# Will this change to a Trainium2 kernel pass its check?

The kernel runs 4 model parts in a row (deberta, vae, musicgen, opt350) on the 8 cores of one Trainium2 chip. It is written with Tile and Bass and kept as a source tree under src/, which a build step joins into one file. The check builds it, runs it in the instruction-level simulator with the race detector on, and compares the outputs with a reference. The source before the change passes.

## The change

~~~diff
--- a/src/common/arena.py
+++ b/src/common/arena.py
@@ -3,6 +3,7 @@
 BF, F32 = mybir.dt.bfloat16, mybir.dt.float32
 SIZE = 212_800
 SCRATCH = SIZE - 640
+SPARE = SIZE - 128
 BANK = 512
 PARTS = (0, 3, 6)
 class Psum:
@@ -17,7 +18,7 @@
         ends = (*PARTS[1:], 8)
         self.parts = [stack.enter_context(self.nc.psum_tensor(f"psum{a}", [128, (b - a) * BANK], F32)) for a, b in zip(PARTS, ends)]
         self.psum = Psum()
-        self.scratch = iter([self.place(f"scratch{i}", [1, 1], F32, SCRATCH + 32 * i) for i in range(20)])
+        self.scratch = iter([self.place(f"scratch{i}", [1, 1], F32, SCRATCH + 32 * i) for i in range(16)])
     def place(self, name, shape, dtype, offset):
         width = mybir.dt.size(dtype) if hasattr(mybir.dt, "size") else {BF: 2, F32: 4}[dtype]
         for n in shape[1:]:
--- a/src/common/params.py
+++ b/src/common/params.py
@@ -1,29 +1,32 @@
-from src.common.arena import BF, F32
+from src.common.arena import BF, F32, SPARE
 class Params:
-    def __init__(self, k, layer, vectors, offset, stream):
+    def __init__(self, k, layer, vectors, offset, stream, wide=()):
         self.k = k
         self.first, rows, pieces = {}, 0, []
-        for name, vec in vectors:
+        for name, vec in (v for v in vectors if v[0] not in wide):
             self.first[name] = rows
-            n = vec.shape[0]
-            full, part = divmod(n, 128)
-            if full:
-                pieces.append((slice(rows, rows + full), 128, vec[0:full * 128].rearrange("(a b) -> a b", b=128)))
-            if part:
-                pieces.append((slice(rows + full, rows + full + 1), part, vec[full * 128:n].unsqueeze(0)))
-            rows += full + (part > 0)
+            n = vec.shape[0] // 128
+            pieces.append((slice(rows, rows + n), vec.rearrange("(a b) -> a b", b=128)))
+            rows += n
         assert rows <= 128
-        self.rows = rows
-        self.raw = k.arena.place(f"{layer}_rows", [rows, 128], BF, offset)
-        self.cols = k.arena.place(f"{layer}_cols", [128, rows], F32, offset + 256)
-        if any(width < 128 for _, width, _ in pieces):
-            k.nc.vector.memset(self.raw[:], 0.0)
-        stream.load(self.raw, *((self.raw[at, 0:width], source) for at, width, source in pieces))
+        self.rows, self.wide = rows, len(wide) * 8
+        self.first |= {name: rows + 8 * i for i, name in enumerate(wide)}
+        self.cols = k.arena.place(f"{layer}_cols", [128, rows + self.wide], F32, offset + 256)
+        if rows:
+            self.raw = k.arena.place(f"{layer}_rows", [rows, 128], BF, offset)
+            stream.load(self.raw, *((self.raw[at, :], source) for at, source in pieces))
+        if wide:
+            self.raw_wide = k.arena.place(f"{layer}_wide", [128, len(wide), 8], BF, SPARE if rows else offset)
+            named = dict(vectors)
+            stream.load(self.raw_wide, *((self.raw_wide[:, i, :], named[name].rearrange("(p a) -> p a", a=8)) for i, name in enumerate(wide)))
     def turn(self, bank):
         k = self.k
-        ps = k.arena.bank_bf(bank)[:, 0:self.rows]
-        k.nc.tensor.transpose(ps, self.raw[:], k.consts.eye[0:self.rows, 0:self.rows])
-        k.nc.vector.tensor_copy(self.cols[:], ps)
+        if self.rows:
+            ps = k.arena.bank_bf(bank)[:, 0:self.rows]
+            k.nc.tensor.transpose(ps, self.raw[:], k.consts.eye[0:self.rows, 0:self.rows])
+            k.nc.vector.tensor_copy(self.cols[:, 0:self.rows], ps)
+        if self.wide:
+            k.nc.vector.tensor_copy(self.cols[:, self.rows:], self.raw_wide[:].rearrange("p n a -> p (n a)"))
     def col(self, name, i=0, p0=0, p1=128):
         c = self.first[name] + i
         return self.cols[p0:p1, c:c + 1]
--- a/src/common/rows.py
+++ b/src/common/rows.py
@@ -18,8 +18,6 @@
     dve.after(act, act.up(nc.scalar.activation(r, r, ACT.Exp, scale=-0.5)))
     free = then() if then else None
     centred = lambda x, xn: dve.up(nc.vector.tensor_scalar(xn, x, mean, r, ALU.subtract, ALU.mult))
-    if len(parts) == 1:
-        return [(dve, centred(*parts[0]))] * 2
     if then:
         first = centred(*parts[0])
         dve.after(*free)
@@ -27,16 +25,15 @@
     act.after(dve, dve.up(nc.vector.scalar_tensor_tensor(shift, mean, -1.0, r, ALU.mult, ALU.mult)))
     x, xn = parts[1]
     return [(dve, centred(*parts[0])), (act, act.up(nc.scalar.activation(xn, x, ACT.Identity, bias=shift, scale=r)))]
-def turn(k, s, xn, hT, gain, bias, ready, banks, same=False):
+def turn(k, s, xn, hT, gain, bias, ready, banks):
     nc, t, steps = k.nc, xn.shape[0], {}
     ranges = (range(SPLIT), range(SPLIT, 8))
     views = [k.arena.bank_bf(b)[:, 0:len(r) * t].rearrange("p (a t) -> p a t", t=t) for b, r in zip(banks, ranges)]
+    for step in ready:
+        s.pe.after(*step)
     for part, blocks in enumerate(ranges):
         for a in blocks:
-            if a in (0, 4):
-                s.pe.after(*ready[a // 4])
-            c = 128 * (a % 4 if same else a)
-            mm = nc.tensor.transpose(views[part][:, a - blocks[0], :], xn[:, c:c + 128], k.consts.eye[0:t, 0:t])
+            mm = nc.tensor.transpose(views[part][:, a - blocks[0], :], xn[:, a:1024:8], k.consts.eye[0:t, 0:t])
         s.pe.up(mm)
     for part, (e, blocks) in enumerate(zip((s.dve, s.act), ranges)):
         e.after(s.pe, s.pe.n - 1 + part)
--- a/src/common/stream.py
+++ b/src/common/stream.py
@@ -10,7 +10,6 @@
                 self.engine.dma_start(out=out, in_=in_).then_inc(sem, 16)
     def hold(self, tensor):
         self.engine.keepalive_nop([self.engine.lower_ap(tensor)])
-    def rows(self, tensor, source, first=0):
-        blocks = source.shape[0] // 128
-        self.load(tensor, (tensor[:, first:first + blocks, :], source.rearrange("(a p) c -> p a c", p=128)))
+    def rows(self, tensor, source, wide=False):
+        self.load(tensor, (tensor[:], source.rearrange("(p a) c -> p a c" if wide else "(a p) c -> p a c", p=128)))
 
--- a/src/musicgen/attention.py
+++ b/src/musicgen/attention.py
@@ -54,8 +54,8 @@
     banks = [k.arena.bank(n) for n in range(2)]
     parts = [(x, m.xn[:, 512 * n:512 * n + 512]) for n, x in enumerate(banks)]
     return turned(k, s, m, which, rows.normalize(k, s, list(zip(banks, ready)), parts, m.small, then, between))
-def turned(k, s, m, which, parts, same=False):
-    return rows.turn(k, s, m.xn, m.hT, k.mp.span("g_" + which, KB), k.mp.span("b_" + which, KB), parts, (2, 3), same)
+def turned(k, s, m, which, parts):
+    return rows.turn(k, s, m.xn, m.hT, k.mp.span("g_" + which, KB), k.mp.span("b_" + which, KB), parts, (2, 3))
 def finish(k, s, m, pe, dve, act):
     s.pe.last(m.xn, m.hT, k.consts.eye, k.arena.psum, *pe)
     s.dve.last(m.xn, m.hT, m.small, k.mp.cols, k.arena.psum, *dve)
@@ -66,13 +66,13 @@
         for n in range(2):
             nc.tensor.matmul(k.arena.bank(n), k.consts.eye[:], source[:], start=True, stop=True)
         keep_warm(k, 7, 6)
-        parts = rows.normalize(k, s, [(source[:], None)], [(source[:], m.xn[:, 0:512])], m.small)
-        ready = turned(k, s, m, "a", parts, same=True)
+        parts = rows.normalize(k, s, [(source[:], None)], [(source[:], m.xn[:, 512 * n:512 * n + 512]) for n in range(2)], m.small)
+        ready = turned(k, s, m, "a", parts)
         kept = list(project(k, s, m, ready, ((4, "q", m.qT, False), (5, "k", m.kT, False), (6, "v", m.v, True))))
         attend(k, s, m, m.kT, m.v, m.mix[0], True, kept)
         s.pe.last(source, m.xn, m.hT, k.consts.eye, k.arena.psum, m.w["q"], m.w["k"], m.w["v"], m.qT, m.kT, m.v, m.p, m.pT)
         s.dve.last(source, m.xn, m.hT, m.small, k.mp.cols, k.arena.psum, m.qT, m.v, m.s, m.p, m.pT, m.soft, k.consts.all32)
-        s.act.last(m.hT, m.small, k.mp.cols, k.consts.eps, k.arena.psum, m.kT, m.s, m.p, m.soft)
+        s.act.last(source, m.xn, m.hT, m.small, k.mp.cols, k.consts.eps, k.arena.psum, m.kT, m.s, m.p, m.soft)
 def to_memory(k, m):
     with k.sections.open("m_cross") as s:
         keep_warm(k, 7, 4)
--- a/src/musicgen/layer.py
+++ b/src/musicgen/layer.py
@@ -5,7 +5,7 @@
         if n == "mem":
             k.stream.load(m.mem, (m.mem[:], k.ins["musicgen_mem"][:, :]))
         else:
-            k.stream.rows(m.w[n], k.ins["musicgen_w_" + n][:, :])
+            k.stream.rows(m.w[n], k.ins["musicgen_w_" + n][:, :], n in ("q", "k", "v", "cq", "ck", "cv", "up"))
 def run(k, m, source, xT, homes, beside):
     with Exchange(k, [m.got[0][:], m.got[1][:], m.got_tail[:], m.got_rows[:], *(h[0] for h in homes)], 4 + len(homes)) as x:
         attention.to_itself(k, m, source)
--- a/src/musicgen/memory.py
+++ b/src/musicgen/memory.py
@@ -1,11 +1,11 @@
 from src.common.gemm import accumulate
-from src.musicgen.config import MB, T
+from src.musicgen.config import MB, MEM, T
 def keys_and_values(k, m):
     nc = k.nc
     with k.sections.open("m_memory") as s:
         ps = k.arena.bank_bf(4)[:, 0:MB * T].rearrange("p (a t) -> p a t", t=T)
         for a in range(MB):
-            mm = nc.tensor.transpose(ps[:, a, :], m.mem[:, 128 * a:128 * a + 128], k.consts.eye[:])
+            mm = nc.tensor.transpose(ps[:, a, :], m.mem[:, a:MEM:MB], k.consts.eye[:])
         s.dve.after(s.pe, s.pe.up(mm))
         s.pe.after(s.dve, s.dve.up(nc.vector.tensor_copy(m.memT[:], ps)))
         out = k.arena.bank(5)
--- a/src/musicgen/mlp.py
+++ b/src/musicgen/mlp.py
@@ -3,7 +3,7 @@
 from src.common.gemm import accumulate
 from src.common.warm import keep_warm
 from src.musicgen.attention import normed, project_out
-from src.musicgen.config import HB, KB, T, TAIL
+from src.musicgen.config import DIM, HB, KB, T, TAIL
 ALU, ACT = mybir.AluOpType, mybir.ActivationFunctionType
 def turned_tail(bank):
     return bank[:, 0:KB * TAIL].rearrange("p (a t) -> p a t", t=TAIL)
@@ -14,15 +14,14 @@
         keep_warm(k, 7, 12)
         steps = project_out(k, s, m.got[1], m.w["co"], 4)
         kept = lambda n: act.up(nc.scalar.copy(m.x[:, 512 * n:512 * n + 512], bank(n)))
-        def turn_tail(blocks):
-            for a in blocks:
-                out = turned_tail(bank(5))[:, a, :]
-                mm = nc.tensor.matmul(out, m.x[:, 128 * a:128 * a + 128], k.consts.eye32[:, T - TAIL:T], start=a == 0, stop=False, skip_group_check=True)
-            return mm
+        def turn_tail(h):
+            for a in range(KB):
+                out = turned_tail(bank(5))[64 * h:64 * h + 64, a, :]
+                nc.tensor.matmul(out, m.x[:, 512 * h + a:512 * h + 512:KB], k.consts.eye32[:, T - TAIL:T], start=a == 0, stop=False, skip_group_check=True)
         def first_half():
             act.after(dve)
             pe.after(act, kept(0))
-            turn_tail(range(4))
+            turn_tail(0)
             keep_warm(k, 7, 4)
         def beside():
             copied.append((act, kept(1)))
@@ -38,11 +37,11 @@
                 mm = nc.tensor.matmul(hidden[:, b, :], w, m.hT[:, a, :], start=a + b == 0, stop=a == KB - 1, skip_group_check=True)
         act.after(pe, pe.up(mm))
         pe.after(*copied[0])
-        turn_tail(range(4, 8))
+        turn_tail(1)
         pe.after(act, act.up(nc.scalar.activation(m.hid[:], hidden, ACT.Gelu_apprx_tanh)))
         tail = turned_tail(bank(6))
         for a in range(KB):
-            mm = accumulate(nc, tail[:, a, :], [(m.w["down"][:, b, 128 * a:128 * a + 128], m.hid[:, b, T - TAIL:T]) for b in range(HB)])
+            mm = accumulate(nc, tail[:, a, :], [(m.w["down"][:, b, a:DIM:KB], m.hid[:, b, T - TAIL:T]) for b in range(HB)])
         dve.after(pe, pe.up(mm))
         dve.up(nc.vector.tensor_copy(m.tail[:], tail))
         dve.last(m.tail)
--- a/src/opt350/config.py
+++ b/src/opt350/config.py
@@ -2,6 +2,7 @@
 KB, HB = DIM // 128, HID // 128
 SCALE = 0.125
 VECTORS = ("b_q", "b_k", "b_v", "b_o", "g_a", "b_a", "b_up", "b_down", "g_m", "b_m")
+WIDE = ("b_o", "g_a", "b_a", "b_down", "g_m", "b_m")
 CORES = ("core_a", "core_b", "hbm")
 SPEC = {f"opt350_w_{n}": (None, CORES) for n in ("q", "k", "v", "up")}
 SPEC |= {f"opt350_b_{n}": (CORES,) for n in ("q", "k", "v", "up")}
--- a/src/opt350/layer.py
+++ b/src/opt350/layer.py
@@ -9,7 +9,7 @@
         elif n == "o":
             k.stream.load(o.w["o"], (o.w["o"][:], k.ins["opt350_w_o"][:, :]))
         else:
-            k.stream.rows(o.w[n], k.ins["opt350_w_" + n][:, :])
+            k.stream.rows(o.w[n], k.ins["opt350_w_" + n][:, :], n != "down")
 def run(k, o, prepare_ride, ride, store):
     flat = [part[:].rearrange("p a t -> p (a t)") for part in o.part]
     with Exchange(k, [o.got[0][:], o.got[1][:], ride[0]], 3) as x:
--- a/src/opt350/tail.py
+++ b/src/opt350/tail.py
@@ -3,7 +3,7 @@
 from src.common.norm import centre, deviation, normalize, square
 from src.common.warm import keep_warm
 from src.opt350 import attention
-from src.opt350.config import B, HB, KB
+from src.opt350.config import B, DIM, HB, KB
 ALU, ACT = mybir.AluOpType, mybir.ActivationFunctionType
 def block(a):
     return slice(128 * a, 128 * a + 128)
@@ -32,7 +32,7 @@
     with k.sections.open("o_mix") as s:
         attention.attend(k, s, o, attention.project(k, s, o))
         s.pe.after(s.dve)
-        parts(k, s, o, 0, lambda a: [(o.w["o"][:, block(a)], o.mix[:])], o.xT)
+        parts(k, s, o, 0, lambda a: [(o.w["o"][:, a:DIM:KB], o.mix[:])], o.xT)
         s.pe.last(*(o.w[n] for n in "qkvo"), o.xT, o.q_diag, o.kT, o.qk, o.ones, o.p16, o.new, o.v_past, o.pT, o.mix, k.consts.eye, k.consts.all32, k.arena.psum)
         s.act.last(o.p, o.small, o.pT, k.arena.psum)
         s.dve.last(o.q, o.k, o.v, o.q_two, o.qk, o.q_diag, o.small, o.p, o.p16, o.new, o.vnew, o.mix, o.xT, k.op.cols, k.consts.all32, k.arena.psum)
@@ -68,7 +68,7 @@
         dve.after(dve)
         dve.up(nc.vector.tensor_tensor(o.x1[:], o.work[:], wide(k.op.span("b_a", KB)), ALU.add))
         dve.after(dve)
-        parts(k, s, o, 1, lambda a: [(o.w["down"][:, b, block(a)], o.hid[:, b, :]) for b in range(HB)], o.x1)
+        parts(k, s, o, 1, lambda a: [(o.w["down"][:, b, a:DIM:KB], o.hid[:, b, :]) for b in range(HB)], o.x1)
         s.pe.last(o.w["up"], o.w["down"], o.x1b, o.hid, o.got[0], o.zb, o.sq, k.consts.eye, k.consts.ones, k.arena.psum)
         s.pool.last(o.x1b, k.op.cols)
         s.act.last(o.work, o.sq, o.stat, k.consts.eps, k.arena.psum)
@@ -89,7 +89,8 @@
                 mm = nc.tensor.transpose(ps[:, block(a)], o.x1b[:, 4 * half + a, 0:B], k.consts.eye[:])
             e.after(pe, pe.up(mm))
             copy = nc.scalar.copy if half == 0 else nc.vector.tensor_copy
-            e.up(copy(o.y[:, 512 * half:512 * half + 512], ps))
+            out = o.y[:].rearrange("t (p a) -> t a p", a=KB)[:, 4 * half:4 * half + 4, :]
+            e.up(copy(out, ps.rearrange("t (a p) -> t a p", a=4)))
         s.pe.last(o.x1b, o.got[1], o.zb, o.sq, k.consts.eye, k.consts.ones, k.arena.psum)
         s.act.last(o.work, o.sq, o.stat, o.y, k.consts.eps, k.arena.psum)
         s.dve.last(o.z, o.zb, o.work, o.stat, o.x1b, o.y, k.op.cols, k.arena.psum)
--- a/src/schedule.py
+++ b/src/schedule.py
@@ -19,7 +19,7 @@
 from src.musicgen.plan import Plan as MusicgenPlan
 from src.opt350 import attention as opt_attention
 from src.opt350 import layer as opt350
-from src.opt350.config import VECTORS as OPT_VECTORS
+from src.opt350.config import VECTORS as OPT_VECTORS, WIDE as OPT_WIDE
 from src.opt350.plan import Plan as OptPlan
 from src.vae import conv, edges, fuse
 from src.vae import layer as vae
@@ -38,15 +38,15 @@
     def read_index(self):
         self.rank_g = self.nc.gpsimd.partition_id()
         self.parity_g = self.rank_g % 2
-def params(k, stream, layer, prefix, names, slot):
-    vectors = [(n, k.ins[prefix + n] if n != "time" else k.ins[prefix + n][0, :]) for n in names]
-    return Params(k, layer, vectors, PARAMS + 512 * slot, stream)
+def params(k, stream, layer, prefix, names, slot, wide=()):
+    vectors = [(n, k.ins[prefix + n][:] if n != "time" else k.ins[prefix + n][0, :]) for n in names]
+    return Params(k, layer, vectors, PARAMS + 512 * slot, stream, wide)
 def early_loads(k, e):
     vae.load(k, e, "k")
     k.consts.load_rest(k.stream)
     k.vp = params(k, k.stream, "v", "vae_", VAE_VECTORS, 1)
-    k.mp = params(k, k.stream, "m", "musicgen_", MUSICGEN_VECTORS, 2)
-    k.op = params(k, k.stream, "o", "opt350_", OPT_VECTORS, 3)
+    k.mp = params(k, k.stream, "m", "musicgen_", MUSICGEN_VECTORS, 2, MUSICGEN_VECTORS)
+    k.op = params(k, k.stream, "o", "opt350_", OPT_VECTORS, 3, OPT_WIDE)
 def beside_vae(k, d, e, m, o):
     def first():
         fuse.first(k, e)
@@ -58,7 +58,7 @@
         turn_back.finish(k, d)
         fuse.second(k, e)
         k.stream.hold(e.norms[1].got[:])
-        musicgen.load(k, m, "o", "mem", "ck", "cv")
+        musicgen.load(k, m, "o")
     def third():
         k.stream.hold(e.got_x[:])
         musicgen.load(k, m, "co", "up")
@@ -96,7 +96,7 @@
         vae.load(k, e, "c1", "c2", "q", "v", "o")
         k.dp.turn(7)
         edges.load(k, e)
-        heads = lambda: musicgen.load(k, m, "q", "k", "v", "cq")
+        heads = lambda: musicgen.load(k, m, "q", "k", "v", "cq", "mem", "ck", "cv")
         deberta.feed_forward(k, d, heads, conv.tokens, e.norms[0].pay)
         vae.run(k, e, d.y0T, beside_vae(k, d, e, m, o))
         opt_attention.clear(k, o)
~~~

## Review

The diff moves musicgen tiles "mem", "ck" and "cv" from the load beside the VAE to the heads callback passed to DeBERTa's feed_forward, and places a wide tile at SPARE. Which offsets do the place calls and the address constants in src/ give?

~~~text
$ grep -rnE 'place\(|PARAMS|SCRATCH|^[A-Z_0-9, ]+ = [^n]*[0-9]{3}' src
src/opt350/config.py:1:B, DIM, HID, PAST = 24, 1024, 512, 128
src/opt350/config.py:2:KB, HB = DIM // 128, HID // 128
src/opt350/config.py:3:SCALE = 0.125
src/opt350/config.py:6:SPEC = {f"opt350_w_{n}": (None, CORES) for n in ("q", "k", "v", "up")}
src/deberta/config.py:1:TOKENS, DIM, HIDDEN = 1280, 768, 3072
src/deberta/config.py:2:KB = DIM // 128
src/deberta/config.py:3:HB = HIDDEN // 128
src/deberta/config.py:5:MINE = 160
src/deberta/config.py:7:QUERIES = 640
src/deberta/config.py:8:WINDOW = TOKENS + 1024
src/musicgen/config.py:1:T, DIM, MEM = 128, 1024, 768
src/musicgen/config.py:2:KB, MB = DIM // 128, MEM // 128
src/musicgen/config.py:3:HID = 512
src/musicgen/config.py:4:HB = HID // 128
src/musicgen/config.py:5:SCALE = 0.125
src/vae/config.py:1:TOKENS, DIM = 1024, 512
src/vae/config.py:2:KB = DIM // 128
src/vae/config.py:3:MINE = 128
src/vae/config.py:6:SCALE = 0.044194174
src/vae/steps.py:6:def place(k, banks, m):
src/vae/steps.py:9:    return k.nc.tensor.matmul(place(k, banks, m), lhsT, rhs, start=first and m % 2 == 0, stop=last, skip_group_check=True)
src/vae/steps.py:21:        ps, a, b = view(place(k, banks, m)), scale[:, m:m + 1], bias[:, m:m + 1]
src/schedule.py:5:from src.common.map import PARAMS
src/schedule.py:43:    return Params(k, layer, vectors, PARAMS + 512 * slot, stream)
src/common/params.py:17:        self.raw = k.arena.place(f"{layer}_rows", [rows, 128], BF, offset)
src/common/params.py:18:        self.cols = k.arena.place(f"{layer}_cols", [128, rows], F32, offset + 256)
src/common/arena.py:4:SIZE = 212_800
src/common/arena.py:5:SCRATCH = SIZE - 640
src/common/arena.py:6:BANK = 512
src/common/arena.py:20:        self.scratch = iter([self.place(f"scratch{i}", [1, 1], F32, SCRATCH + 32 * i) for i in range(20)])
src/common/arena.py:21:    def place(self, name, shape, dtype, offset):
src/common/roots.py:4:STEPS = ((-0.703952253, 0.703952253 * 2.38924456), (-0.5, 1.5))
src/common/consts.py:23:        self.eye32 = arena.place("eye32", [128, 128], F32, offset)
src/common/consts.py:24:        self.eye = arena.place("eye", [128, 128], BF, offset + 512)
src/common/consts.py:25:        self.ones = arena.place("ones", [128, 128], BF, offset + 768)
src/common/consts.py:26:        self.eps = arena.place("eps", [128, 1], F32, offset + 1024)
src/common/consts.py:27:        self.all32 = arena.place("tables32", [128, total], F32, offset + 1056)
src/common/consts.py:29:        self.all = arena.place("tables", [128, total], BF, low)
src/common/exchange.py:4:NODES = 256
src/common/map.py:1:PARAMS = 5_376
(56 lines in all)
~~~

The grep placed PARAMS at 5376 and the twenty scratch words from SCRATCH at 32-byte steps, but its printed lines hold no plan of "mem", "ck" or "cv". src/schedule.py imports the musicgen Plan from src/musicgen/plan.py. At which offsets does that file put the three moved tiles, and who are their neighbours?

~~~text
$ cat -n src/musicgen/plan.py | sed -n '1,60p'
1	from src.common.arena import BF, F32
2	from src.common.map import MUSICGEN_DOWN, MUSICGEN_WEIGHTS, MUSICGEN_WORK
3	from src.musicgen.config import DIM, HB, HID, KB, MB, MEM, T, TAIL
4	class Plan:
5	    def __init__(self, arena):
6	        at, o = arena.place, MUSICGEN_WEIGHTS
7	        self.w = {n: at(f"m_w_{n}", [128, KB, 128], BF, o + 2_048 * i) for i, n in enumerate(("q", "k", "v", "cq"))}
8	        o += 8_192
9	        self.w |= {n: at(f"m_w_{n}", [128, MB, 128], BF, o + 1_536 * i) for i, n in enumerate(("ck", "cv"))}
10	        o += 3_072
11	        self.w |= {n: at(f"m_w_{n}", [128, KB, DIM], BF, o + 16_384 * i) for i, n in enumerate(("o", "co"))}
12	        o += 32_768
13	        self.w["up"] = at("m_w_up", [128, KB, HID], BF, o)
14	        self.mem = at("m_mem", [128, MEM], BF, o + 8_192)
15	        self.memT = at("m_memT", [128, MB, T], BF, o + 9_728)
16	        self.ckT = at("m_ckT", [128, T], BF, o + 11_264)
17	        self.cv = at("m_cv", [128, 128], BF, o + 11_520)
18	        self.w["down"] = at("m_w_down", [128, HB, DIM], BF, MUSICGEN_DOWN)
19	        o = MUSICGEN_WORK
20	        self.x = at("m_x", [T, DIM], F32, o)
21	        self.xn = at("m_xn", [T, DIM], BF, o + 4_096)
22	        self.hT = at("m_hT", [128, KB, T], BF, o + 6_144)
23	        o += 8_192
24	        self.qT = at("m_qT", [128, T], BF, o)
25	        self.kT = at("m_kT", [128, T], BF, o + 256)
26	        self.v = at("m_v", [128, 128], BF, o + 512)
27	        self.s = at("m_s", [T, 2, T], F32, o + 768)
28	        self.p = at("m_p", [T, 2, T], BF, o + 1_792)
29	        self.pT = at("m_pT", [T, 2, T], BF, o + 2_304)
30	        self.mix = [at(f"m_mix{i}", [128, T], BF, o + 2_816 + 256 * i) for i in range(2)]
31	        self.got = [at(f"m_got{i}", [128, 8, T], BF, o + 3_328 + 2_048 * i) for i in range(2)]
32	        self.small = at("m_small", [128, 24], F32, o + 7_424)
33	        self.soft = at("m_soft", [128, 4, 2], F32, o + 7_520)
34	        o += 7_552
35	        self.hid = at("m_hid", [128, HB, T], BF, o)
36	        self.part = at("m_part", [T, DIM], BF, o + 1_024)
37	        self.tail = at("m_tail", [128, KB, TAIL], BF, o + 3_072)
38	        self.got_tail = at("m_got_tail", [128, 8, KB * TAIL], BF, o + 3_456)
39	        o += 7_296
40	        self.got_rows = at("m_got_rows", [128, DIM], BF, o)
41	        self.y2_mine = at("m_y2_mine", [16, DIM], BF, MUSICGEN_WORK + 6_144)
42	        self.y2 = at("m_y2", [128, DIM], BF, MUSICGEN_WORK + 4_096)
~~~

The grep named src/common/map.py as the home of PARAMS at its line 1, without the offsets of the moved tiles. Which other address constants does that file define beside PARAMS?

~~~text
$ cat -n src/common/map.py | sed -n '1,40p'
1	PARAMS = 5_376
2	EDGES = 7_424
3	VAE_WEIGHTS = 7_936
4	MUSICGEN_WORK = VAE_WEIGHTS
5	OPT_WORK = 33_408
6	DEBERTA_UP = VAE_WEIGHTS + 40_960
7	OPT_WEIGHTS = DEBERTA_UP
8	MUSICGEN_DOWN = OPT_WEIGHTS + 16_384
9	DEBERTA_DOWN = DEBERTA_UP + 36_864
10	VAE_WORK = DEBERTA_DOWN
11	DEBERTA_TOKENS = DEBERTA_DOWN + 36_864
12	OPT_DOWN = DEBERTA_TOKENS
13	OPT_TURNED = DEBERTA_TOKENS + 8_192
14	HOME_1 = DEBERTA_TOKENS + 18_432
15	DEBERTA_HEADS = DEBERTA_TOKENS + 30_720
16	MUSICGEN_WEIGHTS = DEBERTA_HEADS
~~~

MUSICGEN_WEIGHTS is DEBERTA_HEADS, DEBERTA_TOKENS + 30720, which sums from lines 1 to 15 of src/common/map.py to 153344; so ck and cv span 161536 to 164608 and m_mem spans 205568 to 207104. VAE_WORK is also an address in this map. Which VAE tiles lie in those ranges?

~~~text
$ cat -n src/vae/plan.py | sed -n '1,60p'
1	from src.common.arena import BF, F32
2	from src.common.map import DEBERTA_TOKENS, EDGES, HOME_1, MUSICGEN_WEIGHTS, VAE_WEIGHTS, VAE_WORK
3	from src.vae.config import DIM, KB, MINE, PAY, RUN
4	class Norm:
5	    def __init__(self, at, n, o):
6	        self.pay = at(f"v_pay{n}", [128, PAY], F32, o)
7	        self.got = at(f"v_got{n}", [128, 8, PAY], F32, o + 128)
8	        self.mean = at(f"v_mean{n}", [128, 2, KB], F32, o + 928)
9	        self.t = at(f"v_t{n}", [128, 3, KB], F32, o + 960)
10	        self.a = at(f"v_a{n}", [128, KB], F32, o + 1_024)
11	        self.b = at(f"v_b{n}", [128, KB], F32, o + 1_056)
12	class Plan:
13	    def __init__(self, arena):
14	        at, o = arena.place, VAE_WEIGHTS
15	        self.w_c = [at(f"v_w_c{i}", [128, 3, KB, DIM], BF, o + 12_288 * i) for i in range(2)]
16	        o += 24_576
17	        self.w = {n: at(f"v_w_{n}", [128, KB, DIM], BF, o + 4_096 * i) for i, n in enumerate("qkvo")}
18	        t = DEBERTA_TOKENS
19	        self.wT = {n: at(f"v_w_{n}T", [128, KB, DIM], BF, MUSICGEN_WEIGHTS + 27_648 + 4_096 * i) for i, n in enumerate("qkv")}
20	        self.w_qk = at("v_w_qk", [128, KB, DIM], BF, t + 18_432)
21	        self.w_vo = at("v_w_vo", [128, KB, DIM], BF, t + 25_600)
22	        self.k_bias = at("v_k_bias", [128, KB], F32, t + 29_696)
23	        self.o_bias = at("v_o_bias", [128, KB], F32, t + 29_728)
24	        self.b16 = at("v_b16", [128, 2 * KB], BF, t + 29_760)
25	        o = VAE_WORK
26	        self.got_x = at("v_got_x", [128, 8, KB, MINE], BF, o)
27	        self.xr = at("v_xr", [128, 8, DIM], BF, o + 8_192)
28	        o += 16_384
29	        self.norms = [Norm(at, n, o + 1_088 * n) for n in range(3)]
30	        o += 3_264
31	        self.h = at("v_h", [128, KB, 2, RUN + 2], BF, o)
32	        self.y = at("v_y", [128, KB, MINE], F32, o + 1_056)
33	        self.x1 = at("v_x1", [128, KB, MINE], F32, o + 3_104)
34	        o += 5_152
35	        self.ends = at("v_ends", [128, KB, 4], F32, o + 2_048)
36	        self.valid = at("v_valid", [128, 4], F32, EDGES)
37	        self.b_time = at("v_b_time", [128, KB], F32, o + 2_144)
38	        self.top = at("v_top", [128, 4], F32, o + 2_176)
39	        self.h3 = at("v_h3", [128, KB, MINE], BF, o + 1_024)
40	        o += 2_208
41	        self.x1b = at("v_x1b", [128, KB, MINE], BF, o)
42	        self.qk = at("v_qk", [128, KB, MINE], BF, o + 1_024)
43	        self.junk = at("v_junk", [128, 2, KB, MINE], BF, o + 2_048)
44	        self.p = at("v_p", [128, 8 * MINE], BF, o + 2_048)
45	        self.pT = at("v_pT", [128, 8, MINE], BF, o + 4_096)
46	        self.x1c = at("v_x1c", [128, KB, MINE], F32, o + 6_144)
47	        self.y1 = at("v_y1", [128, DIM], BF, o + 6_144)
48	        self.rows = at("v_rows", [128, DIM], BF, o + 8_192)
49	        self.home = at("v_home", [MINE, 8, DIM], BF, HOME_1)
~~~

The map also names DeBERTa bases, and DEBERTA_HEADS is the base of the moved musicgen tiles. Which DeBERTa tiles are placed at offsets from those bases?

~~~text
$ grep -rnE 'at\(|\bo \+?= |Consts\(|low\b' src/deberta
src/deberta/plan.py:7:        self.w_up = [at(f"d_w_up{i}", [128, KB, 768], BF, DEBERTA_UP + 9_216 * i) for i in range(4)]
src/deberta/plan.py:8:        self.w_down = [at(f"d_w_down{i}", [128, 6, KB * 128], BF, DEBERTA_DOWN + 9_216 * i) for i in range(4)]
src/deberta/plan.py:9:        o = DEBERTA_TOKENS
src/deberta/plan.py:10:        self.xT = at("d_xT", [128, KB, QUERIES], BF, o)
src/deberta/plan.py:11:        self.k_own = [at(f"d_k_own{i}", [128, 128 * n], BF, o + 7_680 + 1_024 * i) for i, n in enumerate((4, 1))]
src/deberta/plan.py:12:        self.k2_own = [at("d_k2_own0", [128, 256], BF, o + 8_960), at("d_k2_own1", [64, 128], BF, o + 9_472)]
src/deberta/plan.py:13:        self.v_own = at("d_v_own", [128, 5, 192], BF, o + 9_728)
src/deberta/plan.py:14:        self.x_own = at("d_x_own", [HALF, 2, KB * 128], BF, o + 11_648)
src/deberta/plan.py:15:        self.x = [at(f"d_x{i}", [128, KB * 128], BF, o + 15_360 + 1_536 * i) for i in range(5)]
src/deberta/plan.py:16:        self.s = [at(f"d_s{i}", [128, TOKENS], F32, o + 15_360 + 5_120 * i) for i in range(2)]
src/deberta/plan.py:17:        self.p = [at(f"d_p{i}", [128, TOKENS], BF, o + 25_600 + 2_560 * i) for i in range(2)]
src/deberta/plan.py:18:        o += 30_720
src/deberta/plan.py:19:        self.w_qkv = [at(f"d_w_{n}", [128, KB, 192], BF, o + 2_304 * i) for i, n in enumerate("qkv")]
src/deberta/plan.py:20:        o += 6_912
src/deberta/plan.py:21:        self.kT = [at(f"d_kT{i}", [128, TOKENS], BF, o + 2_560 * i) for i in range(2)]
src/deberta/plan.py:22:        o += 5_120
src/deberta/plan.py:23:        self.qT = [at(f"d_qT{i}", [128, QUERIES], BF, o + 1_280 * i) for i in range(2)]
src/deberta/plan.py:24:        self.v = at("d_v", [128, TOKENS // 128, 192], BF, o + 2_560)
src/deberta/plan.py:25:        self.mix = at("d_mix", [128, 5, 192], BF, o + 6_400)
src/deberta/plan.py:26:        o += 8_320
src/deberta/plan.py:27:        self.win = [at(f"d_win{h}", [128, WINDOW], BF, o + 4_608 * h) for h in range(3)]
src/deberta/plan.py:28:        o += 13_824
src/deberta/plan.py:29:        self.pT = [at(f"d_pT{i}", [128, 10, 128], BF, o + 2_560 * i) for i in range(2)]
src/deberta/plan.py:30:        o += 7_680
src/deberta/plan.py:31:        self.mixA = at("d_mixA", [128, 8, HALF], BF, o)
src/deberta/plan.py:32:        self.mixB = at("d_mixB", [128, 8, HALF], BF, o + 1_280)
src/deberta/plan.py:33:        self.gotA = at("d_gotA", [128, 8, HALF], BF, o + 2_560)
src/deberta/plan.py:34:        self.gotB = at("d_gotB", [128, 8, HALF], BF, o + 3_840)
src/deberta/plan.py:35:        o += 5_120
src/deberta/plan.py:36:        self.small = at("d_small", [128, 15, 4], F32, o)
src/deberta/plan.py:37:        self.b_rows = at("d_b_rows", [3, 192], BF, o + 256)
src/deberta/plan.py:38:        self.b = at("d_b", [128, 6], F32, o + 640)
src/deberta/plan.py:39:        o += 672
src/deberta/plan.py:40:        self.w_oA = at("d_w_oA", [128, 4, KB * 128], BF, o)
src/deberta/plan.py:41:        self.w_oB = at("d_w_oB", [128, 2, KB * 128], BF, o + 6_144)
src/deberta/plan.py:42:        o += 9_216
src/deberta/plan.py:43:        self.xoT = at("d_xoT", [128, KB, MINE], BF, o)
src/deberta/plan.py:45:        o = DEBERTA_TOKENS
src/deberta/plan.py:46:        self.z = at("d_z", [128, KB, MINE], F32, o)
src/deberta/plan.py:47:        self.work = at("d_work", [128, KB, MINE], F32, o + 3_840)
(56 lines in all)
~~~

VAE transposed weights start at 180992 and end at 193280, clear of ck, cv and mem; DeBERTa lines 9 and 18-40 put d_kT at 160256 to 165376, over ck and cv, and d_w_oA at 200992 to 207136, over m_mem. The hazards are those overlaps and queue blocking, the channel order of untouched readers, vector lengths and the scratch count. Which lines of src/ name the scratch words, VECTORS, stream.rows, w_oA, o.xT and heads?

~~~text
$ grep -rnE '\.scratch|VECTORS =|VECTORS \+|stream\.rows|w_oA|opt350_x|o\.xT|heads\(|heads,|musicgen_[gb]_|(_x|_g|_b)\b.*SPEC' src
src/opt350/config.py:4:VECTORS = ("b_q", "b_k", "b_v", "b_o", "g_a", "b_a", "b_up", "b_down", "g_m", "b_m")
src/opt350/tail.py:35:        parts(k, s, o, 0, lambda a: [(o.w["o"][:, block(a)], o.mix[:])], o.xT)
src/opt350/tail.py:36:        s.pe.last(*(o.w[n] for n in "qkvo"), o.xT, o.q_diag, o.kT, o.qk, o.ones, o.p16, o.new, o.v_past, o.pT, o.mix, k.consts.eye, k.consts.all32, k.arena.psum)
src/opt350/tail.py:38:        s.dve.last(o.q, o.k, o.v, o.q_two, o.qk, o.q_diag, o.small, o.p, o.p16, o.new, o.vnew, o.mix, o.xT, k.op.cols, k.consts.all32, k.arena.psum)
src/opt350/layer.py:12:            k.stream.rows(o.w[n], k.ins["opt350_w_" + n][:, :])
src/opt350/attention.py:26:        s.pe.up(accumulate(nc, k.arena.bank(1 + i)[:, 0:B], [(o.w[n][:, a, :], o.xT[:, a, :]) for a in range(KB)]))
src/deberta/config.py:9:VECTORS = ("b_o", "g_a", "b_a", "b_down", "g_m", "b_m", "b_up")
src/deberta/layer.py:20:def feed_forward(k, d, load_heads, own, pay):
src/deberta/layer.py:27:    load_heads()
src/deberta/plan.py:40:        self.w_oA = at("d_w_oA", [128, 4, KB * 128], BF, o)
src/deberta/load.py:14:    k.stream.rows(d.w_qkv[0], k.ins["deberta_w_q"][:, :])
src/deberta/load.py:15:    k.stream.rows(d.w_qkv[2], k.ins["deberta_w_v"][:, :])
src/deberta/load.py:34:    k.stream.load(d.w_oA, (d.w_oA[:], rows[0:128]))
src/deberta/load.py:42:        k.stream.rows(w, k.ins["deberta_w_down"][768 * j:768 * j + 768, :])
src/deberta/out.py:12:            nc.tensor.matmul(k.arena.bank(m)[:, 0:MINE], d.w_oA[:, g, 128 * m:128 * m + 128], d.gotA[:, 2 * g:2 * g + 2, :], start=g == 0, stop=False)
src/deberta/out.py:20:    pe.last(d.gotA, d.gotB, d.w_oA, d.w_oB)
src/musicgen/config.py:7:VECTORS = ("g_a", "b_a", "g_c", "b_c", "g_m", "b_m")
src/musicgen/layer.py:8:            k.stream.rows(m.w[n], k.ins["musicgen_w_" + n][:, :])
src/vae/config.py:7:VECTORS = ("g_r1", "b_r1", "b_c1c", "g_r2", "b_r2", "b_c2c", "g_at", "b_at", "b_q", "b_k", "b_v", "b_o", "time")
src/vae/layer.py:11:            k.stream.rows(v.w[n], k.ins["vae_w_" + n][:, :])
src/schedule.py:100:        deberta.feed_forward(k, d, heads, conv.tokens, e.norms[0].pay)
src/schedule.py:111:        musicgen.run(k, m, e.rows, o.xT, homes, beside_musicgen(k, d, m, o, only))
src/common/section.py:18:        word = next(arena.scratch)
src/common/arena.py:20:        self.scratch = iter([self.place(f"scratch{i}", [1, 1], F32, SCRATCH + 32 * i) for i in range(20)])
~~~

The diff moves the load of mem, ck and cv into the heads callback of deberta.feed_forward and changes the list passed beside the VAE. What stands before and after that callback on the loading queue in src/schedule.py?

~~~text
$ cat -n src/schedule.py | sed -n '26,105p'
26	from src.vae import output as vae_output
27	from src.vae.config import VECTORS as VAE_VECTORS
28	from src.vae.plan import Plan as VaePlan
29	class Kernel:
30	    def __init__(self, tc, ins, outs, stack):
31	        self.tc, self.nc, self.ins, self.outs = tc, tc.nc, ins, outs
32	        self.arena = Arena(tc, stack)
33	        self.consts = Consts(self.nc, self.arena, 0)
34	        self.sections = Sections(tc, self.nc, self.arena.psum)
35	        self.stream = Stream(tc, self.nc.sync, "stream", 12)
36	        self.start = Stream(tc, self.nc.scalar, "start", 5)
37	        self.side = Stream(tc, self.nc.gpsimd, "side", 4)
38	    def read_index(self):
39	        self.rank_g = self.nc.gpsimd.partition_id()
40	        self.parity_g = self.rank_g % 2
41	def params(k, stream, layer, prefix, names, slot):
42	    vectors = [(n, k.ins[prefix + n] if n != "time" else k.ins[prefix + n][0, :]) for n in names]
43	    return Params(k, layer, vectors, PARAMS + 512 * slot, stream)
44	def early_loads(k, e):
45	    vae.load(k, e, "k")
46	    k.consts.load_rest(k.stream)
47	    k.vp = params(k, k.stream, "v", "vae_", VAE_VECTORS, 1)
48	    k.mp = params(k, k.stream, "m", "musicgen_", MUSICGEN_VECTORS, 2)
49	    k.op = params(k, k.stream, "o", "opt350_", OPT_VECTORS, 3)
50	def beside_vae(k, d, e, m, o):
51	    def first():
52	        fuse.first(k, e)
53	        k.vp.turn(7)
54	        k.consts.cast()
55	        k.stream.hold(e.norms[0].got[:])
56	        opt350.load(k, o, "k_past", "v_past")
57	    def second():
58	        turn_back.finish(k, d)
59	        fuse.second(k, e)
60	        k.stream.hold(e.norms[1].got[:])
61	        musicgen.load(k, m, "o", "mem", "ck", "cv")
62	    def third():
63	        k.stream.hold(e.got_x[:])
64	        musicgen.load(k, m, "co", "up")
65	    return first, second, third
66	def beside_musicgen(k, d, m, o, only):
67	    def first():
68	        memory.keys_and_values(k, m)
69	        opt_attention.turn_keys(k, o, 0)
70	        k.stream.hold(m.got[0][:])
71	        musicgen.load(k, m, "down")
72	    def second():
73	        opt_attention.turn_keys(k, o, 1)
74	        k.stream.hold(m.got[1][:])
75	        deberta.store_output(k, d, only)
76	    def third():
77	        k.stream.hold(m.got_tail[:])
78	        opt350.load(k, o, "up", "down")
79	    return first, second, third
80	def last_stores(k, m, e, only):
81	    vae_output.store_output(k, e, only)
82	    musicgen_output.store(k, m)
83	def run(tc, ins, outs):
84	    with ExitStack() as stack:
85	        stack.enter_context(tc.manual_schedule())
86	        k = Kernel(tc, ins, outs, stack)
87	        nc = k.nc
88	        d, e, m, o = DebertaPlan(k.arena), VaePlan(k.arena), MusicgenPlan(k.arena), OptPlan(k.arena)
89	        k.read_index()
90	        k.consts.load_eye(k.start)
91	        deberta_load.first(k, d)
92	        keep_warm(k, 4, 7, k.consts.ones)
93	        tables.load(k, tables.LN_EXP)
94	        k.dp = params(k, k.side, "d", "deberta_", DEBERTA_VECTORS, 0)
95	        deberta.project_and_mix(k, d, lambda: early_loads(k, e))
96	        vae.load(k, e, "c1", "c2", "q", "v", "o")
97	        k.dp.turn(7)
98	        edges.load(k, e)
99	        heads = lambda: musicgen.load(k, m, "q", "k", "v", "cq")
100	        deberta.feed_forward(k, d, heads, conv.tokens, e.norms[0].pay)
101	        vae.run(k, e, d.y0T, beside_vae(k, d, e, m, o))
102	        opt_attention.clear(k, o)
103	        only = dict(cond=nc.sync.partition_id() == 0)
104	        turn_back.turn(k, d)
105	        k.mp.turn(7)
~~~

The diff splits turn_tail of src/musicgen/mlp.py by partitions, and each half now issues its own start flag. Which matmul groups stand in bank 5 between the two halves, and which increments do the waits around them name?

~~~text
$ cat -n src/musicgen/mlp.py | sed -n '8,80p'
8	def turned_tail(bank):
9	    return bank[:, 0:KB * TAIL].rearrange("p (a t) -> p a t", t=TAIL)
10	def expand(k, m):
11	    nc, bank = k.nc, k.arena.bank
12	    with k.sections.open("m_mlp") as s:
13	        pe, act, dve = s.pe, s.act, s.dve
14	        keep_warm(k, 7, 12)
15	        steps = project_out(k, s, m.got[1], m.w["co"], 4)
16	        kept = lambda n: act.up(nc.scalar.copy(m.x[:, 512 * n:512 * n + 512], bank(n)))
17	        def turn_tail(blocks):
18	            for a in blocks:
19	                out = turned_tail(bank(5))[:, a, :]
20	                mm = nc.tensor.matmul(out, m.x[:, 128 * a:128 * a + 128], k.consts.eye32[:, T - TAIL:T], start=a == 0, stop=False, skip_group_check=True)
21	            return mm
22	        def first_half():
23	            act.after(dve)
24	            pe.after(act, kept(0))
25	            turn_tail(range(4))
26	            keep_warm(k, 7, 4)
27	        def beside():
28	            copied.append((act, kept(1)))
29	            tables.load(k, tables.GELU)
30	            return copied[0]
31	        copied = []
32	        ready = normed(k, s, m, "m", steps, beside, first_half)
33	        hidden = bank(4).rearrange("p (b t) -> p b t", t=T)
34	        for a in range(KB):
35	            pe.after(*ready[a])
36	            for b in range(HB):
37	                w = m.w["up"][:, a, 128 * b:128 * b + 128]
38	                mm = nc.tensor.matmul(hidden[:, b, :], w, m.hT[:, a, :], start=a + b == 0, stop=a == KB - 1, skip_group_check=True)
39	        act.after(pe, pe.up(mm))
40	        pe.after(*copied[0])
41	        turn_tail(range(4, 8))
42	        pe.after(act, act.up(nc.scalar.activation(m.hid[:], hidden, ACT.Gelu_apprx_tanh)))
43	        tail = turned_tail(bank(6))
44	        for a in range(KB):
45	            mm = accumulate(nc, tail[:, a, :], [(m.w["down"][:, b, 128 * a:128 * a + 128], m.hid[:, b, T - TAIL:T]) for b in range(HB)])
46	        dve.after(pe, pe.up(mm))
47	        dve.up(nc.vector.tensor_copy(m.tail[:], tail))
48	        dve.last(m.tail)
49	        dve.seal(k.arena)
50	        tables.load(k, tables.LN_EXP)
51	        s.pe.last(m.x, m.xn, m.hT, m.hid, m.got[1], m.w["co"], m.w["up"], m.w["down"], k.consts.eye, k.consts.eye32, k.arena.psum)
52	        s.dve.last(m.xn, m.hT, m.small, k.mp.cols, k.arena.psum)
53	        s.act.last(m.x, m.hT, m.small, m.hid, k.mp.cols, k.consts.eps, k.arena.psum)
54	def contract(k, m):
55	    nc = k.nc
56	    with k.sections.open("m_parts") as s:
57	        for n in range(2):
58	            cols = slice(512 * n, 512 * n + 512)
59	            ps = k.arena.bank(2 + n)
60	            s.dve.after(s.pe, s.pe.up(accumulate(nc, ps, [(m.hid[:, b, :], m.w["down"][:, b, cols]) for b in range(HB)])))
61	            s.dve.up(nc.vector.scalar_tensor_tensor(m.part[:, cols], m.x[:, cols], 0.125, ps, ALU.mult, ALU.add))
62	        s.pe.last(m.hid, m.w["down"], k.arena.psum)
63	        s.dve.last(m.x, m.part, k.arena.psum)
~~~

Between the halves in bank 5 lie hidden in bank 4 and the rest of normed after first_half; strided halves of m.x stay inside 512 columns each. o.xT enters musicgen.run. heads runs at deberta/layer.py:27. The lone scratch reader is section.py:18. How does it count scratch words and wait?

~~~text
$ grep -rnE 'sections\.open\(|\.seal\(|scratch|def |sem\b|then_inc|wait_ge|Stream\(|after_all|priority|for .*zip|critical' src/common/section.py
4:    def __init__(self, engine, sem, done):
5:        self.engine, self.sem, self.done, self.n = engine, sem, done, 0
6:    def up(self, inst, by=1):
7:        inst.then_inc(self.sem, by)
10:    def after(self, other, n=None):
12:            self.engine.wait_ge(other.sem, other.n if n is None else n)
13:    def last(self, *tensors):
16:        self.done.setdefault((self.sem, self.n), []).extend(map(whole, tensors))
17:    def seal(self, arena, *tensors):
18:        word = next(arena.scratch)
22:    def __init__(self, tc, nc, psum, sets=2):
26:    def open(self, name, dma=()):
34:    def __init__(self, owner, name, sems, dma):
36:        self.guard = owner.tc.tile_critical(name=name, done=self.done)
39:        self.dma = {d: Steps(nc.sync, sem, self.done) for d, sem in dma.items()}
40:    def __enter__(self):
44:    def __exit__(self, *error):
~~~

Arena line 20 hands out scratch words one by one, and the change keeps sixteen. How many seal and sections.open sites does the whole of src/ hold?

~~~text
$ grep -rnE '\.seal\(|sections\.open\(' src
src/opt350/tail.py:17:    s.dve.seal(k.arena)
src/opt350/tail.py:32:    with k.sections.open("o_mix") as s:
src/opt350/tail.py:41:    with k.sections.open("o_ffn") as s:
src/opt350/tail.py:78:    with k.sections.open("o_result") as s:
src/opt350/attention.py:12:    with k.sections.open(f"o_keys{j}") as s:
src/deberta/layer.py:21:    with k.sections.open("d_out_up") as s:
src/deberta/turn_back.py:7:    with k.sections.open("d_finish") as s:
src/deberta/turn_back.py:19:    with k.sections.open("d_turn_back") as s:
src/deberta/attention.py:151:    with k.sections.open("d_attend") as s:
src/deberta/attention.py:158:        s.dve.seal(k.arena)
src/deberta/attention.py:164:    with k.sections.open("d_attend_end") as s:
src/deberta/attention.py:169:        s.dve.seal(k.arena)
src/deberta/ffn.py:67:    with k.sections.open("d_down") as s:
src/deberta/qkv.py:97:    with k.sections.open("d_project") as s:
src/deberta/qkv.py:124:        s.dve.seal(k.arena)
src/musicgen/output.py:6:    with k.sections.open("m_tail") as s:
src/musicgen/output.py:17:    with k.sections.open("m_fold") as s:
src/musicgen/mlp.py:12:    with k.sections.open("m_mlp") as s:
src/musicgen/mlp.py:49:        dve.seal(k.arena)
src/musicgen/mlp.py:56:    with k.sections.open("m_parts") as s:
src/musicgen/memory.py:5:    with k.sections.open("m_memory") as s:
src/musicgen/attention.py:44:    dve.seal(k.arena)
src/musicgen/attention.py:65:    with k.sections.open("m_self") as s:
src/musicgen/attention.py:77:    with k.sections.open("m_cross") as s:
src/vae/fuse.py:32:    with k.sections.open("v_fuse0") as s:
src/vae/fuse.py:44:    with k.sections.open("v_fuse1") as s:
src/vae/fuse.py:60:    with k.sections.open("v_fuse2") as s:
src/vae/conv.py:12:    with k.sections.open("v_ends") as s:
src/vae/conv.py:21:    with k.sections.open(f"v_conv{n}") as s:
src/vae/conv.py:62:        s.dve.seal(k.arena, g.pay)
src/vae/conv.py:63:        s.dve.seal(k.arena)
src/vae/conv.py:80:        s.dve.seal(k.arena, g.pay)
src/vae/conv.py:81:        s.dve.seal(k.arena)
src/vae/conv.py:83:        s.pool.seal(k.arena)
src/vae/attention.py:22:    with k.sections.open("v_attend") as s:
src/vae/attention.py:78:        dve.seal(k.arena, v.y1)
src/vae/attention.py:79:        dve.seal(k.arena)
~~~

The heads callback runs at line 27 of src/deberta/layer.py, inside feed_forward, according to the grep. Where does the attention output section that reads d_w_oA stand relative to line 27?

~~~text
$ cat -n src/deberta/layer.py | sed -n '1,60p'
1	from src.common.exchange import Exchange
2	from src.deberta import attention, ffn, load, out, qkv
3	def project_and_mix(k, d, load_more):
4	    keys = [t[:] for t in d.kT]
5	    with Exchange(k, [d.gotA[:], d.gotB[64:128], *keys, d.v[:]], 12) as x:
6	        load.windows(k, d, 0)
7	        qkv.project(k, d)
8	        for i in range(2):
9	            x.swap(i, lambda p: qkv.places(d, p)[i])
10	        for i, buffers in enumerate((keys, [d.v[:]])):
11	            x.swapped(i, buffers)
12	        load.own_tokens(k, d)
13	        k.stream.hold(d.v[:])
14	        load.windows(k, d, 1, 2)
15	        attention.attend(k, d, lambda: x.scatter_each(4, lambda r: d.gotA[:, r, :], lambda s: d.mixA[:, s, :]))
16	        inc = x.send(3, d.gotB[64:128], d.mixB[64:128], rearrange="R p S t -> S p R t")
17	        x.arrive_each(4, lambda r: d.gotA[:, r, :])
18	        x.wait(3, inc, d.gotB[64:128])
19	        load.later(k, d, load_more)
20	def feed_forward(k, d, load_heads, own, pay):
21	    with k.sections.open("d_out_up") as s:
22	        ffn.expand(k, d, s, *out.project_out(k, d, s))
23	        s.pe.last(d.zb, d.sq, k.consts.ones)
24	        s.pool.last(d.z, d.zb, d.x1b)
25	        s.act.last(d.work, d.sq, d.stat, d.z, k.dp.cols, k.consts.eps, d.x1b, k.arena.part(6))
26	        s.dve.last(d.z, d.work, d.sq, d.stat, d.bias, d.x1, d.x1b, k.dp.cols, k.arena.part(0), k.arena.part(6))
27	    load_heads()
28	    ffn.contract(k, d, own, pay)
29	def home(d):
30	    return d.home[:], lambda rank: d.home[:, rank], d.y0[:]
31	def store_output(k, d, only):
32	    out, start = k.outs[0], k.nc.sync.dma_start
33	    near = out[0:256, :].rearrange("(p r t) c -> p t r c", p=2, r=8)
34	    far = out[256:1280, :].rearrange("(a p b t) c -> p b t a c", a=4, p=2, b=2)
35	    for p in range(2):
36	        start(out=near[p], in_=d.home[0:16, :, p, :], **only)
37	        for b in range(2):
38	            start(out=far[p, b], in_=d.home[16:80, b:8:2, p, :], **only)
~~~

Feed_forward closes d_out_up before heads, and out.py:20 declares d_w_oA's last reader there. The section-file grep showed seal takes a scratch word, but neither Stream nor its waits. Of the thirteen seal lines in src/, five stand in src/vae/conv.py under a section named v_conv{n}. Are those repeated, so that sixteen words run out?

~~~text
$ cat -n src/vae/conv.py | sed -n '8,86p'
8	def tokens(y0T):
9	    return y0T[:, 0:min(KB, y0T.shape[1]), :].rearrange("p b (h t) -> p b h t", h=2)[:, :, :, 16:80]
10	def first_ends(k, v, y0T):
11	    g = v.norms[0]
12	    with k.sections.open("v_ends") as s:
13	        edges.put(k, s, g, tokens(y0T))
14	        s.pool.last(y0T, g.pay)
15	def prepare(k, v):
16	    nc = k.nc
17	    nc.vector.tensor_tensor(v.b_time[:], k.vp.span("b_c1c", KB), k.vp.span("time", KB), ALU.add)
18	def convolve(k, v, n, src, keep, finish):
19	    nc, g = k.nc, v.norms[n]
20	    gain, bias = (k.vp.span(name + "_r" + str(n + 1), KB) for name in ("g", "b"))
21	    with k.sections.open(f"v_conv{n}") as s:
22	        pe, act, dve = s.pe, s.act, s.dve
23	        picked = edges.pick(k, s, v, g)
24	        done = groupnorm.combine(k, s, v, n, gain, bias, lambda: fuse.in_gap(k, v, s, n))
25	        act.after(dve, done)
26	        own = []
27	        for b in range(KB):
28	            out = v.h[:, b, :, 1:RUN + 1]
29	            own.append(act.up(nc.scalar.activation(out, src[:, b], ACT.Silu, bias=g.b[:, b:b + 1], scale=g.a[:, b:b + 1])))
30	        ends = edges.activate(k, s, v, g, picked)
31	        def step(m, j, a, start, stop):
32	            ps = k.arena.bank(m)[:, 0:MINE]
33	            return nc.tensor.matmul(ps, v.w_c[n][:, j, a, 128 * m:128 * m + 128], v.h[:, a, :, j:j + RUN], start=start, stop=stop)
34	        if n == 1:
35	            tables.load(k, tables.LN_EXP)
36	        for a in range(KB):
37	            pe.after(act, own[a])
38	            for m in range(KB):
39	                step(m, 1, a, a == 0, False)
40	        pe.after(dve, ends)
41	        for m in range(KB):
42	            for a in range(KB):
43	                for j in (0, 2):
44	                    mm = step(m, j, a, False, a == KB - 1 and j == 2)
45	            pe.up(mm)
46	            keep(s, m, k.arena.bank(m)[:, 0:MINE])
47	        s.pe.last(v.w_c[n], v.h, g.got, k.consts.all32, k.arena.psum)
48	        s.pool.last(g.got, v.ends)
49	        s.act.last(v.h, v.ends, g.a, g.b)
50	        groupnorm.combined(s, g, v.ends, v.valid, v.h, k.vp.cols, k.arena.psum)
51	        finish(s)
52	def first(k, v, y0T):
53	    g = v.norms[1]
54	    def keep(s, m, ps):
55	        s.act.after(s.pe)
56	        s.dve.after(s.act, s.act.up(k.nc.scalar.activation(v.y[:, m, :], ps, ACT.Identity, bias=v.b_time[:, m:m + 1], accum_out=g.pay[:, m:m + 1])))
57	        s.dve.up(k.nc.vector.tensor_tensor_reduce(v.junk[:, 1, m, :], v.y[:, m, :], v.y[:, m, :], 1.0, 0.0, ALU.mult, ALU.add, g.pay[:, KB + m:KB + m + 1]))
58	    def finish(s):
59	        s.pool.after(s.act)
60	        edges.put(k, s, g, runs(v.y[:]))
61	        s.dve.after(s.pool)
62	        s.dve.seal(k.arena, g.pay)
63	        s.dve.seal(k.arena)
64	        s.pool.last(v.y)
65	        s.act.last(y0T, v.y, v.b_time, k.arena.psum)
66	        s.dve.last(v.y, v.junk)
67	    convolve(k, v, 0, tokens(y0T), keep, finish)
68	def second(k, v, y0T):
69	    g, x = v.norms[2], tokens(y0T)
70	    def keep(s, m, ps):
71	        pair = lambda t: t.rearrange("p (u t) -> p u t", u=2)
72	        s.dve.after(s.pe)
73	        s.act.after(s.dve, s.dve.up(k.nc.vector.scalar_tensor_tensor(
74	            pair(v.x1[:, m, :]), pair(ps), k.vp.col("b_c2c", m), x[:, m], ALU.add, ALU.add, accum_out=g.pay[:, m:m + 1])))
75	        s.pool.after(s.dve)
76	        s.act.up(k.nc.scalar.activation(v.junk[:, 0, m, :], v.x1[:, m, :], ACT.Square, accum_out=g.pay[:, KB + m:KB + m + 1]))
77	        s.pool.up(k.nc.gpsimd.tensor_copy(v.x1b[:, m, :], v.x1[:, m, :]))
78	    def finish(s):
79	        s.dve.after(s.act)
80	        s.dve.seal(k.arena, g.pay)
81	        s.dve.seal(k.arena)
82	        s.pool.last(v.x1b)
83	        s.pool.seal(k.arena)
84	        s.pool.last(v.x1)
85	        s.act.last(v.y, v.x1, v.junk)
86	        s.dve.last(y0T, v.x1)
~~~

Conv is no loop: first uses two seal sites at lines 62 and 63, second uses three at 80, 81 and 83, so the lines show no repetition there. Whether attend repeats was not read. Still open: repeats elsewhere, start-flag scope in bank 5, opt350 output interleaving and Stream's waits. How does the changed kernel come out?

## Verdict

1. The change gives partition p the channels 8p to 8p+7 (6p to 6p+5 for mem), so weights, vectors, transposes and tails move together. o.xT enters musicgen.run as an argument of its own and carries the new order into attention.py:26, where the wide opt350 weights match.
2. m.x begins at MUSICGEN_WORK, which is VAE_WEIGHTS, over old VAE weights, so an early read would be bad. turn_tail(0) reads columns up to 512 after kept(0); turn_tail(1) reads 512 to 1024 after copied[0]. Both halves land on channel 8p+a.
3. Each half has its own start flag in bank 5. The halves write partitions 0-63 and 64-127. The scope of the flag was not read; likely harmless, open.
4. The early load: mem spans 205568-207104 under d_w_oA (200992-207136), and ck and cv span 161536-164608 under d_kT. d_w_oA is released at out.py:20, likely within d_out_up, before load_heads at layer.py:27. VAE wT spans 180992-193280, clear of both. Stream's waits were not read.
5. Scratch: thirteen seal lines are listed in src/; conv uses its five once. Sixteen words likely suffice, but repeats elsewhere were not excluded. Words end at SIZE-128, where SPARE begins; the opt350 wide tile needs 6*8*2 = 96 bytes.
6. Interleaved halves of o.y touch disjoint elements; the detector's treatment was not read, open.
7. The heaviest risk is step 3; it likely comes out safe.

Forecast: passes.

## The check

~~~text
tile_stack_deberta_vae_musicgen_opt350.py: 49 modules, 2231 lines
Relative error of output 0 in the simulator: 2.824e-03
Relative error of output 1 in the simulator: 3.828e-03
Relative error of output 2 in the simulator: 4.705e-03
Relative error of output 3 in the simulator: 8.277e-03
1 passed
~~~

## What the pass rests on

The check passed, so the partition halves and the start flag of bank 5 gave correct sums, though it does not show why. The split of turn_tail keeps the first pass inside columns that kept(0) wrote, while m.x lies over VAE weights from 7936 on. Does the check fail when the first pass reads all 1024 columns?

In src/musicgen/mlp.py, turn_tail(0) waits for kept(0), the copy of columns 0 to 511 of m.x; kept(1) writes the rest later. The changed channel order strides over the row, so the safety rests on cutting the transpose by output partitions, which keeps the first pass in columns 0 to 511. Without the cut, the first pass reads columns 512 to 1023 before kept(1), where MUSICGEN_WORK equals VAE_WEIGHTS and v_w_c0 lay. The kernel should fail as a bad read of m.x; the second pass would rewrite bank 5.

~~~diff
--- a/src/musicgen/mlp.py
+++ b/src/musicgen/mlp.py
@@ -16,8 +16,8 @@
         kept = lambda n: act.up(nc.scalar.copy(m.x[:, 512 * n:512 * n + 512], bank(n)))
         def turn_tail(h):
             for a in range(KB):
-                out = turned_tail(bank(5))[64 * h:64 * h + 64, a, :]
-                nc.tensor.matmul(out, m.x[:, 512 * h + a:512 * h + 512:KB], k.consts.eye32[:, T - TAIL:T], start=a == 0, stop=False, skip_group_check=True)
+                out = turned_tail(bank(5))[:, a, :]
+                nc.tensor.matmul(out, m.x[:, a:DIM:KB], k.consts.eye32[:, T - TAIL:T], start=a == 0, stop=False, skip_group_check=True)
         def first_half():
             act.after(dve)
             pe.after(act, kept(0))
~~~

The run likely stops in m_mlp with a read of m_x reported as potentially conflicting with v_w_c0 (or uninitialized), at the matmul in turn_tail; if that check stays silent, a RaceCondition on m_x.

~~~text
tile_stack_deberta_vae_musicgen_opt350.py: 49 modules, 2231 lines
E   concourse.bass_interp.WorkerFailure: Worker process crashed during simulation: 1 (exit code 1), 2 (exit code 1), 3 (exit code 1), 4 (exit code 1), 5 (exit code 1), 6 (exit code 1), 7 (exit code 1), 8 (exit code 1)
E   Worker 1 raised RuntimeError: Attempt to read data for sbuf tensor timed_kernel/m_x_251 (id: 162) accessed memory that's potentially conflicting with
E     - timed_kernel/v_w_c0_186 (debug: Some(OpDebugInfo(OpDebugInfoData { op_name: None, tensorizer_id: None, filename: Some("tile_stack_deberta_vae_musicgen_opt350.py"), lineno: Some(70), bass_funcname: Some("common_arena__Arena.place"), kernel_name: Some("test_tile_stack_deberta_vae_musicgen_opt350:timed_kernel"), 
E    [len(self.mem_ids) = 231]
E   caused by RuntimeError: in instruction I-6174: OpDebugInfo(OpDebugInfoData { op_name: None, tensorizer_id: None, filename: Some("tile_stack_deberta_vae_musicgen_opt350.py"), lineno: Some(1366), bass_funcname: Some("musicgen_mlp__expand.<locals>.turn_tail"), kernel_name: Some("test_tile_stack_deberta_vae_musicgen_opt350:timed_kernel"), 
E   (The other workers' errors are in this exception's `raised`, and on stderr.)
1 failed
~~~

## Why

In src/musicgen/mlp.py, turn_tail(0) waits for kept(0), the ACT copy that fills columns 0 to 511 of m.x. In the changed kernel each of its matmuls reads every eighth column of that half; turn_tail(1) follows the wait on copied[0], which is kept(1). With both passes reading columns a:DIM:KB, all eight workers crashed, and worker 1 named m_x in turn_tail as potentially conflicting with v_w_c0, which starts at the same address. That patch also widened the output to all partitions. The runs do not isolate the second start flag in bank 5, the earlier loads, the scratch count or the interleaved writes to o.y. In these runs, the first transpose pass held while it read the columns kept(0) had copied, and failed when it reached columns that kept(1) had yet to copy.

Read before the verdict: src/musicgen/plan.py:1-60, src/common/map.py:1-40, src/vae/plan.py:1-60, src/schedule.py:26-105, src/musicgen/mlp.py:8-80, src/deberta/layer.py:1-60, src/vae/conv.py:8-86.
